# Will this change to a Trainium2 kernel pass its check?

The kernel runs 3 model parts in a row (gemma1b, dsv2, olmo1) on the 8 cores of one Trainium2 chip. It is written with Tile and Bass and kept as a source tree under src/, which a build step joins into one file. The check builds it, runs it in the instruction-level simulator with the race detector on, and compares the outputs with a reference. The source before the change passes.

## The change

~~~diff
--- a/src/dsv2/layer.py
+++ b/src/dsv2/layer.py
@@ -7,39 +7,27 @@
     loads = {name: (w, rows(env, name)) for w, name in ((m.wkv, "w_kv"), (m.wq, "w_q"), (m.lift, "w_lift"))}
     loads["w_o"] = pieces(m.wo, rows(env, "w_o"), (1,))
     return loads
-def fold(nc, s, m, c, w, k, freed, pool=False):
+def fold(nc, s, m, c, w, k, freed):
     g = lambda k: gain(c, "dsv2_g_a")[:, k : k + 1]
     if k + G < TILES:
         term = m.wtmp[:, k % 2, : w.shape[2]]
-        line, engine = (s.pool, nc.gpsimd) if pool else (s.act, nc.scalar)
         if k - 2 in freed:
-            engine.wait_ge(s.dve.sem, freed[k - 2])
-        if pool:
-            made = line.up(nc.gpsimd.tensor_scalar(term, w[:, k + G, :], g(k + G), None, ALU.mult))
-        else:
-            made = line.up(nc.scalar.activation(term, w[:, k + G, :], ACT.Copy, scale=g(k + G)))
-        nc.vector.wait_ge(line.sem, made)
+            nc.scalar.wait_ge(s.dve.sem, freed[k - 2])
+        nc.vector.wait_ge(s.act.sem, s.act.up(nc.scalar.activation(term, w[:, k + G, :], ACT.Copy, scale=g(k + G))))
         freed[k] = s.dve.up(nc.vector.scalar_tensor_tensor(w[:, k, :], w[:, k, :], g(k), term, ALU.mult, ALU.add))
     else:
         freed[k] = s.dve.up(nc.vector.tensor_scalar(w[:, k, :], w[:, k, :], g(k), None, ALU.mult))
-def fold_kv(env, m, tiles):
-    freed = {}
-    return (m.wkv, m.wtmp, env.c.gain), lambda s, i: [fold(env.nc, s, m, env.c, m.wkv, k, freed) for k in tiles(i)]
-def fold_q(env, m, tiles):
-    freed, nc = {}, env.nc
-    def work(s, i):
-        ks = tiles(i)
-        for k in ks:
-            fold(nc, s, m, env.c, m.wq, k, freed, pool=k % 2)
-        part = slice(ks[0], ks[-1] + 1)
-        nc.gpsimd.wait_ge(s.dve.sem, freed[ks[-1]])
-        q = m.wq[:, part, :].rearrange("p k (h e) -> p k h e", h=2)[:, :, :, 128:192]
-        s.pool.up(nc.gpsimd.tensor_copy(m.wqr[:, part, :].rearrange("p k (h e) -> p k h e", h=2), q))
-    return (m.wq, m.wqr, m.wtmp, env.c.gain), work
-def pack_kv(env, m):
+def folding(env, m, q, kv):
+    work = lambda w, tiles, freed: lambda s, i: [fold(env.nc, s, m, env.c, w, k, freed) for k in tiles(i)]
+    return (m.wq, m.wkv, m.wtmp, env.c.gain), work(m.wq, q, {}), work(m.wkv, kv, {})
+def pack(env, m):
+    nc = env.nc
     with env.lanes.section("dsv2.pack", [m.wkv, m.wkr]) as s:
         kv = m.wkv[:, :G, 512:576].unsqueeze(2).to_broadcast([128, G, 2, 64])
-        s.pool.up(env.nc.gpsimd.tensor_copy(m.wkr[:].rearrange("p k (r e) -> p k r e", r=2), kv))
+        s.pool.up(nc.gpsimd.tensor_copy(m.wkr[:].rearrange("p k (r e) -> p k r e", r=2), kv))
+    with env.lanes.section("dsv2.pack", [m.wq, m.wqr]) as s:
+        q = m.wq[:, :G, :].rearrange("p k (h e) -> p k h e", h=2)[:, :, :, 128:192]
+        s.pool.up(nc.gpsimd.tensor_copy(m.wqr[:].rearrange("p k (h e) -> p k h e", h=2), q))
 def lift_loads(env, m):
     out = []
     for name, tensors in (("w_gate", (m.gate0, m.gate1)), ("w_up", (m.up0, m.up1))):
--- a/src/dsv2/queries.py
+++ b/src/dsv2/queries.py
@@ -1,12 +1,12 @@
 from src.common import norms
 from src.common.consts import ACT, ALU
 from src.dsv2.config import FOLDED, GEMMA_TILES as G, SCALE, TILES
-ORDER = ((0, 1, 2), (2, 0, 1))
+ORDER = (2, 0, 1)
 def products(env, m, half):
     nc, b = env.nc, env.banks
     y = (m.yall0, m.yall1)[half]
     with env.lanes.section("dsv2.queries", [y, m.wq, m.wqr, *b[:3]]) as s:
-        for n in ORDER[half]:
+        for n in ORDER:
             for j in range(y.shape[2]):
                 k = FOLDED * half + j
                 w = m.wqr[:, k, :] if n == 2 else m.wq[:, k, 192 * n : 192 * n + 128]
--- a/src/gemma1b/ffn.py
+++ b/src/gemma1b/ffn.py
@@ -25,14 +25,14 @@
     with env.lanes.section("gemma.ffn", uses) as s:
         s.warm()
         moving = lambda k: m.hall0[:, :, k, :] if k < SPLIT else m.hall1[:, :, k - SPLIT, :]
-        ready = _lift(nc, s, m, b[0:6], TILES_ROWS, m.hida, moving, 8 * FIRST, SPLIT)
+        ready = _lift(nc, s, m, b[0:6], TILES_ROWS, m.hida, moving, 8 * FIRST, SPLIT, lambda i: other[1](s, i))
         s.release(m.hall0, m.hall1, m.gate, m.up0, m.up1, m.act, *b[:3])
         out = ffn.in_halves(SPLIT, m.parta0, m.parta1)
-        _lower(nc, s, m, b[3:7], range(TILES), m.hida, out, ready, 8 * FIRST, (SPLIT, m.parta0, m.parta1), lambda i: other[1](s, i))
-def lift_piece(env, m, first, last, banks=(0, 1, 2), other=((), None)):
+        _lower(nc, s, m, b[3:7], range(TILES), m.hida, out, ready, 8 * FIRST, (SPLIT, m.parta0, m.parta1), lambda i: other[2](s, i))
+def lift_piece(env, m, first, last, banks=(0, 1, 2)):
     nc, lanes, b = env.nc, env.lanes, [env.banks[i] for i in banks]
-    with lanes.section("gemma.lift", [m.hallc, m.gate, m.up0, m.up1, m.act, m.hidb, *b[: min(3, last - first)], *other[0]]) as s:
-        _lift(nc, s, m, b[0:3], TILES_ROWS[first:last], m.hidb, lambda k: m.hallc[:, :, k, :], 8 * (OWN - FIRST), between=other[1] and (lambda i: other[1](s, i)))
+    with lanes.section("gemma.lift", [m.hallc, m.gate, m.up0, m.up1, m.act, m.hidb, *b[: min(3, last - first)]]) as s:
+        _lift(nc, s, m, b[0:3], TILES_ROWS[first:last], m.hidb, lambda k: m.hallc[:, :, k, :], 8 * (OWN - FIRST))
 def lower_piece(env, m, first, last):
     nc, lanes, b = env.nc, env.lanes, env.banks
     with lanes.section("gemma.lower", [m.hidb, (m.down0, m.down1)[first // SPLIT], (m.down0, m.down1)[(last - 1) // SPLIT], m.partb, *b[3 : 3 + min(3, last - first)]]) as s:
--- a/src/schedule.py
+++ b/src/schedule.py
@@ -90,10 +90,11 @@
     stream.gate()
     down0, down1 = g_layer.lower_loads(env, g)
     more = d_layer.attention_loads(env, d)
-    stream.run((down0, [more["w_kv"]], down1, [more["w_q"]], [more["w_lift"]]))
+    stream.run(([more["w_q"]], down0, [more["w_kv"]], down1, [more["w_lift"]]))
     d_ffn.prepare(env, d.gate0, d.gate1, d.up0)
     d_keys.prepare(env, d)
-    g_ffn.first(env, g, d_layer.fold_kv(env, d, lambda i: [i] if i < 5 else range(5, 9) if i == 8 else []))
+    q, kv = {3: (0, 1), 4: (2, 3), 5: (4, 5), 6: (6, 7, 8)}, {4: (0,), 5: (1,), 6: (2,), 7: (3,), 8: range(4, 9)}
+    g_ffn.first(env, g, d_layer.folding(env, d, lambda i: q.get(i, ()), lambda i: kv.get(i, ())))
 def dsv2_attention(env, d, g, o):
     nc, tc, stream = env.nc, env.tc, env.stream
     lifts = d_layer.lift_loads(env, d)
@@ -104,7 +105,7 @@
         stream.gate()
         more = d_layer.attention_loads(env, d)
         stream.batch(lifts[0])
-        d_layer.pack_kv(env, d)
+        d_layer.pack(env, d)
         g_ffn.lift_piece(env, g, 0, 4)
         nc.scalar.preload_act_table_set(LOG_EXP)
         g_fold.run(env, g, False, d.y0a)
@@ -116,10 +117,11 @@
         stream.gate()
         stream.run((more["w_o"], *([load] for load in lifts[1:3])))
         nc.scalar.preload_act_table_set(GELU)
-        g_ffn.lift_piece(env, g, 4, 7, (3, 4, 0), d_layer.fold_q(env, d, lambda i: ((0, 1, 2), (3, 4, 5), (6, 7, 8))[i]))
+        g_ffn.lift_piece(env, g, 4, 7, banks=(3, 4, 0))
         d_ffn.prepare(env, d.up1)
         d_ffn.prepare_lower(env, d)
-        stream.batch(lifts[3])
+        k = o_layer.loads(env, o)["k"]
+        stream.run(([lifts[3]], k[:1], k[1:2], k[2:3], k[3:]))
         nc.scalar.preload_act_table_set(LOG_EXP)
         d_queries.squares(env, d)
         d_queries.products(env, d, 0)
@@ -142,6 +144,8 @@
         r.gather(3, d.h2a[:])
         g_ffn.lower_piece(env, g, 0, 9)
         d_attn_out.run(env, d, True)
+        stream.gate()
+        stream.batch(*d_layer.lower_loads(env, d)[0])
         r.gather(4, d.h2b[:])
         r.scatter(5, g.partb[:])
         stream.arrival(env.lanes, d.hall2b, g.arrived)
@@ -149,14 +153,13 @@
 def dsv2_ffn(env, d, o):
     stream = env.stream
     stream.gate()
-    stream.run(d_layer.lower_loads(env, d))
     more = o_layer.loads(env, o)
-    for loads in (more["k"][:2], more["k"][2:], more["qkv"][:1], more["qkv"][1:], more["v"], more["wo"]):
-        stream.batch(*loads)
+    stream.run((d_layer.lower_loads(env, d)[1], more["qkv"][:1], more["qkv"][1:], more["v"], more["wo"]))
     d_ffn.lift(env, d)
+    o_cache.run(env, o, 0)
+    o_cache.run(env, o, 1, banks=(3, 4, 7))
     d_ffn.pack_more(env, d)
-    d_ffn.lift_piece(env, d, 0, 2)
-    d_ffn.lift_piece(env, d, 2, 4)
+    d_ffn.lift_piece(env, d, 0, 1)
     d_ffn.lower(env, d)
 def tail(env, g, d, o, outs):
     nc, tc = env.nc, env.tc
@@ -164,22 +167,23 @@
     into = [d.sumsa[:], o.hall[:], o.mixall[:], d.sumsb0[:], d.sumsb1[:], o.res[:], y0[:], y1[0][:], y1[1][:], o.rows[:]]
     with Round(tc, into) as r:
         r.scatter(0, d.parta[:])
-        d_ffn.lift_piece(env, d, 4, 6)
+        d_ffn.lift_piece(env, d, 1, 3)
         nc.scalar.preload_act_table_set(LOG_EXP)
         g_fold.start(env, g, True)
         d_fold.first(env, d)
-        o_cache.run(env, o, 0)
+        o_cache.run(env, o, 2)
         o_entry.start(env, o, d.y1t)
-        o_cache.run(env, o, 1, banks=(3, 4, 5))
+        o_cache.run(env, o, 3, banks=(3, 4, 5))
         o_entry.finish(env, o)
         r.gather(1, o.h[:])
         r.scatter(5, d.y1t[:, :, 0:6].rearrange("p (s n) t -> p s n t", s=8))
-        o_cache.run(env, o, 2)
         g_fold.finish(env, g, True, env.c.y0t)
-        o_cache.run(env, o, 3, banks=(3, 4, 5))
+        nc.scalar.preload_act_table_set(SILU)
+        d_ffn.lift_piece(env, d, 3, 6)
         g_output.rows(env, g)
         g_output.own(env, g, y0)
         r.to_rank0(6, g.nat[:48, :], g_output.place(y0))
+        nc.scalar.preload_act_table_set(LOG_EXP)
         d_ffn.lower_piece(env, d, 0, 8)
         r.scatter(3, d.partb0[:])
         on_rank0(tc, lambda: g_output.store(env, y0, outs[0]))
~~~

## Review

The diff moves o_layer.loads "k" and the first of d_layer.lower_loads earlier in src/schedule.py and the w_q load to the front of its stream.run. Which stream gates, rounds and sections stand around these moved loads in src/schedule.py, lines 80 to 159?

~~~text
$ cat -n src/schedule.py | sed -n '80,159p'
80	        stream.gate()
81	        stream.run(([lifts[1]], [lifts[2]]))
82	        g_attn_out.run(env, g)
83	        r.gather(3, g.h20[:])
84	        r.gather(4, g.h21[:])
85	        r.gather(5, g.h2c[:])
86	        stream.sent(env.lanes, [g.pause, g.pause, g.pause])
87	        setup.fill_rest(nc, env.lanes, env.arena, env.c, t)
88	def gemma_ffn(env, g, d):
89	    stream = env.stream
90	    stream.gate()
91	    down0, down1 = g_layer.lower_loads(env, g)
92	    more = d_layer.attention_loads(env, d)
93	    stream.run((down0, [more["w_kv"]], down1, [more["w_q"]], [more["w_lift"]]))
94	    d_ffn.prepare(env, d.gate0, d.gate1, d.up0)
95	    d_keys.prepare(env, d)
96	    g_ffn.first(env, g, d_layer.fold_kv(env, d, lambda i: [i] if i < 5 else range(5, 9) if i == 8 else []))
97	def dsv2_attention(env, d, g, o):
98	    nc, tc, stream = env.nc, env.tc, env.stream
99	    lifts = d_layer.lift_loads(env, d)
100	    with Round(tc, [g.sumsa0[:], g.sumsa1[:], d.yall0[:], d.yall1[:], d.latall[:]]) as r:
101	        r.scatter(0, g.parta0[:])
102	        r.scatter(1, g.parta1[:])
103	        stream.sent(env.lanes)
104	        stream.gate()
105	        more = d_layer.attention_loads(env, d)
106	        stream.batch(lifts[0])
107	        d_layer.pack_kv(env, d)
108	        g_ffn.lift_piece(env, g, 0, 4)
109	        nc.scalar.preload_act_table_set(LOG_EXP)
110	        g_fold.run(env, g, False, d.y0a)
111	        r.gather(2, d.y0a[:, :FOLDED, :])
112	        r.gather(3, d.y0a[:, FOLDED:, :])
113	        d_latent.run(env, d)
114	        r.gather(4, d.lat[:])
115	        stream.sent(env.lanes, [g.pause])
116	        stream.gate()
117	        stream.run((more["w_o"], *([load] for load in lifts[1:3])))
118	        nc.scalar.preload_act_table_set(GELU)
119	        g_ffn.lift_piece(env, g, 4, 7, (3, 4, 0), d_layer.fold_q(env, d, lambda i: ((0, 1, 2), (3, 4, 5), (6, 7, 8))[i]))
120	        d_ffn.prepare(env, d.up1)
121	        d_ffn.prepare_lower(env, d)
122	        stream.batch(lifts[3])
123	        nc.scalar.preload_act_table_set(LOG_EXP)
124	        d_queries.squares(env, d)
125	        d_queries.products(env, d, 0)
126	        d_keys.rotary(env, d)
127	        d_queries.products(env, d, 1)
128	        d_queries.turn(env, d)
129	        d_keys.run(env, d)
130	    env.nc.gpsimd.tensor_copy(env.c.y0t[:, :, :OWN], d.y0a[:])
131	    d_scores.run(env, d)
132	def dsv2_out(env, d, g, o):
133	    stream = env.stream
134	    with Round(env.tc, [d.sumsx[:], d.sums0[:], d.sums1[:], d.hall2a[:], d.hall2b[:], g.sumsb[:]]) as r:
135	        d_mix.start(env, d)
136	        r.scatter(0, d.partx[:])
137	        d_mix.products(env, d, 0)
138	        r.scatter(1, d.part0[:])
139	        d_mix.products(env, d, 1)
140	        r.scatter(2, d.part1[:])
141	        d_attn_out.run(env, d, False)
142	        r.gather(3, d.h2a[:])
143	        g_ffn.lower_piece(env, g, 0, 9)
144	        d_attn_out.run(env, d, True)
145	        r.gather(4, d.h2b[:])
146	        r.scatter(5, g.partb[:])
147	        stream.arrival(env.lanes, d.hall2b, g.arrived)
148	        env.nc.scalar.preload_act_table_set(SILU)
149	def dsv2_ffn(env, d, o):
150	    stream = env.stream
151	    stream.gate()
152	    stream.run(d_layer.lower_loads(env, d))
153	    more = o_layer.loads(env, o)
154	    for loads in (more["k"][:2], more["k"][2:], more["qkv"][:1], more["qkv"][1:], more["v"], more["wo"]):
155	        stream.batch(*loads)
156	    d_ffn.lift(env, d)
157	    d_ffn.pack_more(env, d)
158	    d_ffn.lift_piece(env, d, 0, 2)
159	    d_ffn.lift_piece(env, d, 2, 4)
~~~

The lines show stream.run, stream.batch, stream.gate, stream.sent and stream.arrival around the moved loads; the diff puts the first of lower_loads before r.gather(4). What do gate, run and batch in src/common/stream.py wait on, and which queue carries the loads?

~~~text
$ cat -n src/common/stream.py | sed -n '1,75p'
1	class Stream:
2	    DEPTH = 8
3	    def __init__(self, tc):
4	        self.tc, self.turn = tc, 0
5	        self.sems = [tc.alloc_semaphore(f"stream{i}") for i in range(self.DEPTH)]
6	        self.lines = {name: tc.alloc_semaphore(name) for name in ("pace", "left")}
7	        self.counts, self.last, self.need = dict.fromkeys(self.lines, 0), "pace", None
8	    def tick(self):
9	        self._tick(self.tc.nc.tensor, "pace")
10	    def _tick(self, engine, name):
11	        engine.nop().then_inc(self.lines[name], 1)
12	        self.counts[name] += 1
13	        self.last = name
14	    def sent(self, lanes, pause=()):
15	        with lanes.section("sent", list(pause[:1])) as s:
16	            s.pool.up(self.tc.nc.gpsimd.nop())
17	            for t in pause:
18	                self.tc.nc.gpsimd.wait_ge(s.pool.sem, s.pool.n)
19	                s.pool.up(self.tc.nc.gpsimd.memset(t[:], 0.0))
20	            self._tick(self.tc.nc.gpsimd, "left")
21	    def arrival(self, lanes, tensor, scratch):
22	        with lanes.section("arrival", [tensor, scratch]) as s:
23	            got = s.pool.up(self.tc.nc.gpsimd.tensor_copy(scratch[0:1, 0:1], tensor[0:1, 0, 0, 0:1]))
24	            self.tc.nc.gpsimd.wait_ge(s.pool.sem, got)
25	            self._tick(self.tc.nc.gpsimd, "left")
26	    def gate(self, ahead=False):
27	        name = "pace" if ahead else self.last
28	        self.need = self.lines[name], self.counts[name] + ahead
29	    def batch(self, *loads, queue=None):
30	        queue = queue or self.tc.nc.sync
31	        sem = self.sems[self.turn % self.DEPTH]
32	        loads = list(loads)
33	        tensors = list({id(load[0]): load[0] for load in loads}.values())
34	        with self.tc.tile_critical(name=f"load{self.turn}", done={(sem, 16 * len(loads)): [t[:] for t in tensors]}):
35	            if self.need:
36	                queue.wait_ge(*self.need)
37	                self.need = None
38	            for tensor, source, *dst in loads:
39	                queue.dma_start(dst[0] if dst else tensor[:], source).then_inc(sem, 16)
40	        self.turn += 1
41	    def run(self, batches):
42	        for loads in batches:
43	            self.batch(*loads)
44	def pieces(tensor, source, cuts, dst=None):
45	    dst = tensor[:] if dst is None else dst
46	    edges = [0, *cuts, source.shape[1]]
47	    return [(tensor, source[:, a:z, :], dst[:, a:z, :]) for a, z in zip(edges, edges[1:])]
~~~

A batch waits on a gate count only once, on the sync queue unless a queue is named, and the eight stream semaphores are reused by turn. Open hazards: load targets overlapping live tiles, semaphore reuse, gate order. The diff's d and o tiles need offsets: what does src/dsv2/plan.py set?

~~~text
$ cat -n src/dsv2/plan.py | sed -n '1,60p'
1	from src.common.arena import BF16, CONST, F32, WEIGHT as W, WORK as A
2	TABLE = {
3	    "wkv": (W + 69312, [128, 16, 576], BF16),
4	    "wq": (W + 87744, [128, 16, 384], BF16),
5	    "wqr": (W + 100032, [128, 9, 128], BF16),
6	    "lift": (W + 104128, [128, 4, 512], BF16),
7	    "wo": (W + 108224, [128, 2, 2048], BF16),
8	    "gate0": (W + 116480, [128, 5568], BF16),
9	    "gate1": (W + 127616, [128, 5568], BF16),
10	    "up0": (W, [128, 5568], BF16),
11	    "up1": (W + 11136, [128, 5568], BF16),
12	    "down0": (W + 22272, [128, 6, 1024], BF16),
13	    "down1": (W + 34560, [128, 6, 1024], BF16),
14	    "wkr": (A + 25152, [128, 9, 128], BF16),
15	    "wtmp": (A + 39712, [128, 2, 576], F32),
16	    "y0a": (CONST + 5536, [128, 9, 32], BF16),
17	    "yall0": (W + 138752, [128, 8, 5, 32], BF16),
18	    "yall1": (W + 141312, [128, 8, 4, 32], BF16),
19	    "sqall": (W + 143360, [128, 9, 256], BF16),
20	    "rsq": (A + 53952, [128, 2], F32),
21	    "xga": (A + 13280, [128, 16, 6], F32),
22	    "xgb": (A + 13664, [128, 16, 26], F32),
23	    "sq": (A + 15328, [128, 9, 32], BF16),
24	    "sqa": (A + 15328, [128, 16, 6], BF16),
25	    "sqb": (A + 15520, [128, 16, 26], BF16),
26	    "lv": (A + 13280, [128, 4, 256], BF16),
27	    "rs": (A + 17376, [128, 32], F32),
28	    "lat": (A + 17504, [128, 5, 32], BF16),
29	    "latg": (A + 17824, [128, 4, 32], F32),
30	    "lsq": (A + 18336, [128, 4, 32], BF16),
31	    "lrs": (A + 18592, [128, 32], F32),
32	    "mixa": (A + 18720, [128, 2, 48], BF16),
33	    "mixb": (A + 18912, [128, 2, 208], BF16),
34	    "latall": (A + 29920, [128, 8, 5, 32], BF16),
35	    "q": (A + 32480, [128, 3, 256], BF16),
36	    "kn": (A + 34016, [128, 2, 256], BF16),
37	    "kr": (A + 16352, [128, 2, 256], BF16),
38	    "v": (A + 36064, [128, 2, 256], BF16),
39	    "t": (A + 47008, [128, 2, 256], F32),
40	    "kt": (A + 20736, [128, 2, 256], F32),
41	    "sm": (W + 146944, [128, 4, 256], F32),
42	    "st": (A + 53888, [128, 16], F32),
43	    "p": (W + 138752, [128, 4, 256], BF16),
44	    "inv": (W + 140800, [128, 2, 256], F32),
45	    "pt": (W + 144896, [128, 2, 2, 256], BF16),
46	    "partx": (A + 37088, [128, 8, 16, 6], BF16),
47	    "part0": (A + 38624, [128, 8, 8, 26], BF16),
48	    "part1": (A + 41952, [128, 8, 8, 26], BF16),
49	    "sumsx": (A + 22848, [128, 8, 16, 6], BF16),
50	    "sums0": (A + 24384, [128, 8, 8, 26], BF16),
51	    "sums1": (A + 27712, [128, 8, 8, 26], BF16),
52	    "x1": (A + 32480, [128, 16, 32], F32),
53	    "h2a": (A + 16352, [128, 16, 6], BF16),
54	    "h2b": (A + 16544, [128, 16, 26], BF16),
55	    "hall2a": (A + 3328, [128, 8, 16, 6], BF16),
56	    "hall2b": (A + 4864, [128, 8, 16, 26], BF16),
57	    "ha": (A + 17504, [128, 16, 48], BF16),
58	    "hb0": (A + 37088, [128, 8, 208], BF16),
59	    "hb1": (A + 40416, [128, 8, 208], BF16),
60	    "act": (A + 34560, [128, 3, 208], F32),
~~~

The plan puts wtmp at A+39712 with two slots, which the diff's folding gives to both wq and wkv with separate empty freed dictionaries. Hazard: kv term k=0 may overwrite q's slot unread. In src/gemma1b/ffn.py, in which order does first call _lift and _lower?

~~~text
$ cat -n src/gemma1b/ffn.py | sed -n '1,60p'
1	from src.common import ffn
2	from src.common.consts import ACT
3	from src.gemma1b.config import FIRST, HIDDEN_TILES, LATE, OWN, SPLIT, TILES
4	TILES_ROWS = [(i, rows) for i, (_, rows) in enumerate(HIDDEN_TILES)]
5	AT = [at for at, _ in HIDDEN_TILES]
6	ROWS = [rows for _, rows in HIDDEN_TILES]
7	def _lift(nc, s, m, banks, tiles, hid, moving, columns, split=0, between=None):
8	    return ffn.lift(
9	        nc, s, banks, tiles, TILES,
10	        lambda i, k: m.gate[:, k, AT[i] : AT[i] + ROWS[i]],
11	        lambda i, k: m.up0[:, k, AT[i] : AT[i] + ROWS[i]] if k < LATE else m.up1[:, k - LATE, AT[i] : AT[i] + ROWS[i]],
12	        moving,
13	        ACT.Gelu_apprx_tanh, lambda i: m.act[:, i, :], lambda i: hid[: ROWS[i], i, :], columns, split, between=between,
14	    )
15	def _lower(nc, s, m, banks, outs, hid, out, ready, columns, halves=None, between=None):
16	    down = lambda n, k: m.down0[: ROWS[k], k, 128 * n : 128 * n + 128] if n < SPLIT else m.down1[: ROWS[k], k, 128 * (n - SPLIT) : 128 * (n - SPLIT) + 128]
17	    ffn.lower(
18	        nc, s, banks, outs, len(ROWS), down,
19	        lambda k: hid[: ROWS[k], k, :], ready,
20	        out, columns, lambda bank: bank.rearrange("p (c t) -> p c t", c=8), halves, between,
21	    )
22	def first(env, m, other):
23	    nc, b = env.nc, env.banks
24	    uses = [m.hall0, m.hall1, m.gate, m.up0, m.up1, m.down0, m.down1, m.act, m.hida, m.parta0, m.parta1, *b[:7], *other[0]]
25	    with env.lanes.section("gemma.ffn", uses) as s:
26	        s.warm()
27	        moving = lambda k: m.hall0[:, :, k, :] if k < SPLIT else m.hall1[:, :, k - SPLIT, :]
28	        ready = _lift(nc, s, m, b[0:6], TILES_ROWS, m.hida, moving, 8 * FIRST, SPLIT)
29	        s.release(m.hall0, m.hall1, m.gate, m.up0, m.up1, m.act, *b[:3])
30	        out = ffn.in_halves(SPLIT, m.parta0, m.parta1)
31	        _lower(nc, s, m, b[3:7], range(TILES), m.hida, out, ready, 8 * FIRST, (SPLIT, m.parta0, m.parta1), lambda i: other[1](s, i))
32	def lift_piece(env, m, first, last, banks=(0, 1, 2), other=((), None)):
33	    nc, lanes, b = env.nc, env.lanes, [env.banks[i] for i in banks]
34	    with lanes.section("gemma.lift", [m.hallc, m.gate, m.up0, m.up1, m.act, m.hidb, *b[: min(3, last - first)], *other[0]]) as s:
35	        _lift(nc, s, m, b[0:3], TILES_ROWS[first:last], m.hidb, lambda k: m.hallc[:, :, k, :], 8 * (OWN - FIRST), between=other[1] and (lambda i: other[1](s, i)))
36	def lower_piece(env, m, first, last):
37	    nc, lanes, b = env.nc, env.lanes, env.banks
38	    with lanes.section("gemma.lower", [m.hidb, (m.down0, m.down1)[first // SPLIT], (m.down0, m.down1)[(last - 1) // SPLIT], m.partb, *b[3 : 3 + min(3, last - first)]]) as s:
39	        _lower(nc, s, m, b[3:6], range(first, last), m.hidb, lambda n: m.partb[:, :, n, :], (), 8 * (OWN - FIRST))
~~~

The plan gave offsets for d tiles, with no end times. The diff issues o's k loads and the first of d's lower loads earlier, so the other tiles on those bytes matter. Which tiles does every plan place in the WEIGHT region, and at which offsets?

~~~text
$ grep -rnE '\((W|WEIGHT)( \+ [0-9]+)?, \[|^    "(k|qkv|v|wo|down0|down1|partb|parta|up1|gate)[0-9ab]*": ' src
src/olmo1/plan.py:4:    "v": (W + 46848, [128, 96, 128], BF16),
src/olmo1/plan.py:5:    "wq": (W + 96000, [128, 16, 256], BF16),
src/olmo1/plan.py:6:    "wk": (W + 104192, [128, 16, 256], BF16),
src/olmo1/plan.py:7:    "wv": (W + 138752, [128, 16, 256], BF16),
src/olmo1/plan.py:8:    "wo0": (W + 112384, [128, 8, 256], BF16),
src/olmo1/plan.py:9:    "wo1": (W + 146944, [128, 8, 256], BF16),
src/gemma1b/plan.py:3:    "wk": (W, [128, 9, 256], BF16),
src/gemma1b/plan.py:4:    "wv": (W + 4608, [128, 9, 256], BF16),
src/gemma1b/plan.py:5:    "wq": (W + 9216, [128, 9, 256], BF16),
src/gemma1b/plan.py:6:    "wo": (W + 13824, [128, 2, 1152], BF16),
src/gemma1b/plan.py:7:    "gate": (W + 22080, [128, 9, 864], BF16),
src/gemma1b/plan.py:8:    "up0": (W + 37632, [128, 7, 864], BF16),
src/gemma1b/plan.py:9:    "up1": (W + 49728, [128, 2, 864], BF16),
src/gemma1b/plan.py:10:    "down0": (W + 53184, [128, 7, 640], BF16),
src/gemma1b/plan.py:11:    "down1": (W + 62144, [128, 7, 512], BF16),
src/gemma1b/plan.py:23:    "xq": (W + 69312, [128, 2, 1152], BF16),
src/gemma1b/plan.py:24:    "sqq": (W + 73920, [128, 9, 192], BF16),
src/gemma1b/plan.py:27:    "v": (A + 43168, [128, 3, 256], BF16),
src/gemma1b/plan.py:33:    "pause": (W + 79744, [128, 1024], BF16),
src/gemma1b/plan.py:59:    "parta0": (A + 6912, [128, 8, 5, 32], BF16),
src/gemma1b/plan.py:60:    "parta1": (A + 9472, [128, 8, 4, 32], BF16),
src/gemma1b/plan.py:61:    "partb": (A, [128, 8, 9, 16], BF16),
src/dsv2/plan.py:3:    "wkv": (W + 69312, [128, 16, 576], BF16),
src/dsv2/plan.py:4:    "wq": (W + 87744, [128, 16, 384], BF16),
src/dsv2/plan.py:5:    "wqr": (W + 100032, [128, 9, 128], BF16),
src/dsv2/plan.py:6:    "lift": (W + 104128, [128, 4, 512], BF16),
src/dsv2/plan.py:7:    "wo": (W + 108224, [128, 2, 2048], BF16),
src/dsv2/plan.py:8:    "gate0": (W + 116480, [128, 5568], BF16),
src/dsv2/plan.py:9:    "gate1": (W + 127616, [128, 5568], BF16),
src/dsv2/plan.py:10:    "up0": (W, [128, 5568], BF16),
src/dsv2/plan.py:11:    "up1": (W + 11136, [128, 5568], BF16),
src/dsv2/plan.py:12:    "down0": (W + 22272, [128, 6, 1024], BF16),
src/dsv2/plan.py:13:    "down1": (W + 34560, [128, 6, 1024], BF16),
src/dsv2/plan.py:17:    "yall0": (W + 138752, [128, 8, 5, 32], BF16),
src/dsv2/plan.py:18:    "yall1": (W + 141312, [128, 8, 4, 32], BF16),
src/dsv2/plan.py:19:    "sqall": (W + 143360, [128, 9, 256], BF16),
src/dsv2/plan.py:38:    "v": (A + 36064, [128, 2, 256], BF16),
src/dsv2/plan.py:41:    "sm": (W + 146944, [128, 4, 256], F32),
src/dsv2/plan.py:43:    "p": (W + 138752, [128, 4, 256], BF16),
src/dsv2/plan.py:44:    "inv": (W + 140800, [128, 2, 256], F32),
(44 lines in all)
~~~

The plans show d.wkv at W+69312, d.wq at W+87744, d.wqr at W+100032, and olmo1's v at W+46848. In src/gemma1b/ffn.py, first calls _lift before _lower. Which tiles do o_layer.loads' four k loads name in src/olmo1?

~~~text
$ grep -rnE '"k[0-9a-z]*"|\.k[0-9]?\b|"hall"|def loads|pieces\(' src/olmo1
src/olmo1/layer.py:2:def loads(env, m):
src/olmo1/layer.py:7:        "k": [(t, k[:, CHUNK * i : CHUNK * i + CHUNK, :]) for i, t in enumerate((m.k0, m.k1, m.k2, m.k3))],
src/olmo1/plan.py:16:    "hall": (A + 13280, [128, 8, 16, 6], BF16),
src/olmo1/cache.py:5:    keys = (m.k0, m.k1, m.k2, m.k3)[chunk]
src/olmo1/scores.py:7:    keys = (m.k0, m.k1, m.k2, m.k3)
~~~

The loads of k name four tiles, k0 to k3, from src/olmo1/layer.py:7, but no placement was printed for them. If one lies on d.wq or d.wqr bytes, the queries that follow in src/schedule.py:125-129 are at risk. Which offsets do they have in src/olmo1/plan.py?

~~~text
$ cat -n src/olmo1/plan.py | sed -n '1,40p'
1	from src.common.arena import BF16, F32, WEIGHT as W, WORK as A
2	TABLE = {
3	    **{f"k{i}": (W + 71424 + 6144 * i, [128, 24, 128], BF16) for i in range(4)},
4	    "v": (W + 46848, [128, 96, 128], BF16),
5	    "wq": (W + 96000, [128, 16, 256], BF16),
6	    "wk": (W + 104192, [128, 16, 256], BF16),
7	    "wv": (W + 138752, [128, 16, 256], BF16),
8	    "wo0": (W + 112384, [128, 8, 256], BF16),
9	    "wo1": (W + 146944, [128, 8, 256], BF16),
10	    "mean": (A + 3264, [128, 6], F32),
11	    "cen": (A + 2496, [128, 16, 6], F32),
12	    "cg": (A + 2880, [128, 16, 6], F32),
13	    "sq": (A + 20320, [128, 16, 6], BF16),
14	    "rs": (A + 20704, [128, 8], F32),
15	    "h": (A + 20512, [128, 16, 6], BF16),
16	    "hall": (A + 13280, [128, 8, 16, 6], BF16),
17	    "qk": (A + 14816, [128, 192], BF16),
18	    "turned": (A + 15200, [128, 192], F32),
19	    "qr": (A + 15968, [128, 192], BF16),
20	    "vt": (A + 16352, [128, 96], F32),
21	    "prod": (A + 16736, [128, 96], F32),
22	    "s": (A + 17120, [128, 96], F32),
23	    "st": (A + 17504, [128, 16], F32),
24	    "p": (A + 17568, [128, 128], BF16),
25	    "inv": (A + 17824, [128, 96], F32),
26	    "pt": (A + 18336, [128, 96], BF16),
27	    "new": (A + 18528, [128, 128], F32),
28	    "t": (A + 19040, [128, 96], F32),
29	    "mix": (A + 19424, [128, 2, 48], BF16),
30	    "mixall": (A + 52256, [128, 8, 2, 48], BF16),
31	    "res": (A + 30400, [128, 8, 2, 6], BF16),
32	    "yt": (A + 30592, [128, 96], BF16),
33	    "rows": (A + 7424, [128, 1792], BF16),
34	    "y": (A + 31296, [128, 256], BF16),
35	}
~~~

The plan puts k2 at W+83712 and k3 at W+89856, each 6144 bytes by the stride, so both reach into d.wq (W+87744, 12288 bytes), while schedule.py:125 and 127 read wq after the new k loads. How does src/common/arena.py place a tile and treat one that overlaps?

~~~text
$ grep -rnE . src/common/arena.py
1:from types import SimpleNamespace
2:from concourse import mybir
3:BF16, F32 = mybir.dt.bfloat16, mybir.dt.float32
4:CONST, WORK, WEIGHT, END = 0, 7616, 61696, 212800
5:class Arena:
6:    def __init__(self, nc, stack):
7:        self.nc = nc
8:        self.base = -(-nc.sbuf_base // 64) * 64
9:        self.slab = stack.enter_context(nc.sbuf_tensor("arena", [128, END // 4], F32, align_bytes=64))
10:        assert nc.sbuf_base - self.base >= END, (nc.sbuf_base, self.base)
11:        self.banks = [stack.enter_context(nc.psum_tensor(f"bank{i}", [128, 512], F32)) for i in range(8)]
12:    def lay(self, prefix, table):
13:        out = {}
14:        for name, (at, shape, dtype) in table.items():
15:            size = 2 if dtype == BF16 else 4
16:            for n in shape[1:]:
17:                size *= n
18:            assert at % 32 == 0 and at + size <= END, (prefix, name, at, size)
19:            out[name] = self.nc.alloc_sbuf_tensor_at(f"{prefix}_{name}", shape, dtype, offset=self.base + at)
20:        return SimpleNamespace(**out)
21:def half(bank):
22:    return bank[:, :].bitcast(BF16)
~~~

The arena file lays raw tensors at fixed offsets, with nothing there that refuses an overlap. So k2 and k3 would replace wq before products reads it, unless the library refuses or orders it. In lib/concourse, where are tile_critical and overlap or release of raw tensors defined?

~~~text
$ grep -rnE 'def (tile_critical|.*overlap|.*release|.*critical)|[Oo]verlap(s|ping)?.*(tensor|tile|address|read)|uninit|another tensor|stale' lib/concourse
(library or docs, not printed)
~~~

The grep pointed to lib/concourse/tile_rust.pyi:847-849 for tile_critical and its data waits, and to lib/concourse/timeline_sim.py:176 for a flag on unwritten reads. What do tile_rust.pyi lines 830 to 895 say about how a critical section with done orders accesses to raw memory?

~~~text
$ cat -n lib/concourse/tile_rust.pyi | sed -n '825,895p'
(library or docs, not printed)
~~~

The stub lines 825-895 gave the done signature and no rule for overlapped raw memory. The open question is whether Tile orders by address and whether the simulator reports a read of bytes that another tensor overwrote. Which lines in docs speak of alloc_sbuf_tensor_at, overlapping raw tensors or reads of another tensor's bytes?

~~~text
$ grep -rnE 'alloc_sbuf_tensor_at|[Oo]verlapping|same (bytes|memory|address)|by address|belongs? to|other tensor|another (tensor|tile)|overwritten|[Uu]nwritten|bad read' docs
(library or docs, not printed)
~~~

The docs grep pointed to docs/trainium-docs/programming-models/02-tile.md:154: tensors that alloc_sbuf_tensor_at put on shared bytes under different names count as aliases, unless the kernel builds its own SBTensorHandle for one, and outside a section's body and at its edges Tile orders their accesses as it would overlapping ones of a single tensor. What do lines 140 to 180 there say happens when one alias is read after another was written?

~~~text
$ cat -n docs/trainium-docs/programming-models/02-tile.md | sed -n '130,185p'
(library or docs, not printed)
~~~

Line 154 of 02-tile.md, in the list for sections with done=, gives the order between aliases outside a section's body and at its edges; lines 140-180 name no refusal for reading one after the other was written. So k2 and k3 likely load first and products reads later. Still open: whether the simulator reports that read or compares wrong outputs, and the wtmp order. What does the check print?

## Verdict

1. The change loads w_q first, folds wq and wkv inside g_ffn.first, packs wqr and wkr afterwards, and loads k0 to k3 beside lifts[3], ahead of d_queries.products.
2. Before, the k loads stood in dsv2_ffn (src/schedule.py:153-155), behind both products calls (lines 125 and 127).
3. Placement: wq occupies W+87744 to 87744 + 16*384*2 = 100032. k2 occupies W+83712 to 83712 + 24*128*2 = 89856, and k3 W+89856 to 96000 (src/olmo1/plan.py:3). One wq tile is 384*2 = 768 bytes, so the two cover wq tiles 0 to 9 and part of 10.
4. The diff's products still reads m.wq[:, k, 192*n ...] for n below 2, after those loads. wqr, from W+100032, lies above k3. k0 to k2 also cross wkv, whose later readers were not followed.
5. The batch behind a Stream.gate (src/common/stream.py:26-40) waits for one earlier count, which cannot cover later readers. With the alias order at the edges of sections (02-tile.md:154), the order is likely fold, k load, products. That likely leaves no race on wq, but the bytes are k's by then.
6. Open: wtmp is shared by two freed dictionaries, and the common lift and lower code was not read; stream semaphore reuse has Tile's counting at 02-tile.md:157; the early lower loads were not checked against other tiles.
7. The wq overwrite weighs most: products reads bytes that are now k2's and k3's. The simulator likely reports that read; otherwise the outputs would be wrong.

Forecast: bad read.

## The check

~~~text
tile_stack_gemma1b_dsv2_olmo1.py: 48 modules, 1851 lines
E   concourse.bass_interp.WorkerFailure: Worker process crashed during simulation: 2 (exit code 1), 4 (exit code 1), 7 (exit code 1)
E   Worker 2 raised RuntimeError: Attempt to read data for sbuf tensor timed_kernel/dsv2_wq_177 (id: 90) accessed memory that's potentially conflicting with
E     - timed_kernel/olmo_k2_247 (debug: Some(OpDebugInfo(OpDebugInfoData { op_name: None, tensorizer_id: None, filename: Some("tile_stack_gemma1b_dsv2_olmo1.py"), lineno: Some(22), bass_funcname: Some("common_arena__Arena.lay"), kernel_name: Some("test_tile_stack_gemma1b_dsv2_olmo1:timed_kernel"), 
E    [len(self.mem_ids) = 205]
E   caused by RuntimeError: in instruction I-1677: OpDebugInfo(OpDebugInfoData { op_name: None, tensorizer_id: None, filename: Some("tile_stack_gemma1b_dsv2_olmo1.py"), lineno: Some(753), bass_funcname: Some("dsv2_queries__products"), kernel_name: Some("test_tile_stack_gemma1b_dsv2_olmo1:timed_kernel"), 
E   (The other workers' errors are in this exception's `raised`, and on stderr.)
1 failed
~~~

## Finding the cause

The check printed that products (dsv2_queries) read dsv2_wq whose bytes belong to olmo_k2, as the offsets gave. Under k0 to k2 lie also wkv at W+69312 and gemma's xq, sqq and pause; the cure needs the readers of wkv. Which lines of src/ use wkv, wkr, wq, wqr or pause, and in which files?

~~~text
$ grep -rnE '\.(wkv|wkr|wq|wqr|pause)\b' src
src/olmo1/layer.py:8:        "qkv": [(m.wq, rows("w_q")), (m.wk, rows("w_k")), (m.wv, rows("w_v"))],
src/olmo1/token.py:5:    uses = [m.hall, m.wq, m.wk, m.wv, m.qk, m.turned, m.qr, m.vt, m.prod, c.turn64, c.gain, *b[:3]]
src/olmo1/token.py:8:        for i, w in enumerate((m.wq, m.wk, m.wv)):
src/gemma1b/queries.py:6:    uses = [m.xgq, m.sqq, m.wq, m.qprod, m.qraw, m.qsq, m.qt, m.rq, c.ones, c.gain, c.eps, c.csq, b[6], b[1], b[3]]
src/gemma1b/queries.py:12:                last = nc.tensor.matmul(bank[:, :Q], m.wq[:, k, 128 * part : 128 * part + 128], m.xgq[:, k, :], start=k == 0, stop=k == TILES - 1)
src/gemma1b/layer.py:6:    return (m.wk, runs("w_k")), (m.wq, runs("w_q")), (m.wv, runs("w_v")), (m.wo, rows(env, "w_o"))
src/schedule.py:86:        stream.sent(env.lanes, [g.pause, g.pause, g.pause])
src/schedule.py:116:        stream.sent(env.lanes, [g.pause])
src/dsv2/latent.py:7:    uses = [m.y0a, m.sq, m.rs, m.wkv, m.wkr, m.lat, m.latg, m.lsq, m.lrs, c.ones, c.gain, c.eps, b[5], b[6], b[7]]
src/dsv2/latent.py:14:                w = m.wkv[:, k, 128 * n : 128 * n + 128] if n < L else m.wkr[:, k, :]
src/dsv2/queries.py:8:    with env.lanes.section("dsv2.queries", [y, m.wq, m.wqr, *b[:3]]) as s:
src/dsv2/queries.py:12:                w = m.wqr[:, k, :] if n == 2 else m.wq[:, k, 192 * n : 192 * n + 128]
src/dsv2/layer.py:7:    loads = {name: (w, rows(env, name)) for w, name in ((m.wkv, "w_kv"), (m.wq, "w_q"), (m.lift, "w_lift"))}
src/dsv2/layer.py:22:    return (m.wq, m.wkv, m.wtmp, env.c.gain), work(m.wq, q, {}), work(m.wkv, kv, {})
src/dsv2/layer.py:25:    with env.lanes.section("dsv2.pack", [m.wkv, m.wkr]) as s:
src/dsv2/layer.py:26:        kv = m.wkv[:, :G, 512:576].unsqueeze(2).to_broadcast([128, G, 2, 64])
src/dsv2/layer.py:27:        s.pool.up(nc.gpsimd.tensor_copy(m.wkr[:].rearrange("p k (r e) -> p k r e", r=2), kv))
src/dsv2/layer.py:28:    with env.lanes.section("dsv2.pack", [m.wq, m.wqr]) as s:
src/dsv2/layer.py:29:        q = m.wq[:, :G, :].rearrange("p k (h e) -> p k h e", h=2)[:, :, :, 128:192]
src/dsv2/layer.py:30:        s.pool.up(nc.gpsimd.tensor_copy(m.wqr[:].rearrange("p k (h e) -> p k h e", h=2), q))
~~~

wkv has its last printed reads in src/dsv2/latent.py:14, run before the k loads, so no printed matmul reads wkv after k0 and k1 are loaded, while wq is read in queries.py:12. The wtmp order between q and kv terms stayed open. Where does src/common/ffn.py call between, and what does scalar wait on?

~~~text
$ grep -rnE . src/common/ffn.py
1:from src.common.consts import ALU
2:def lift(nc, s, banks, tiles, depth, gate, up, moving, act_fn, act, hidden, columns, split=0, tick=None, between=None):
3:    pe, sc, dve = s.pe, s.act, s.dve
4:    ring, counts, fulls = 3 if split else len(banks), [], {}
5:    def products(bank, at, w, m, ks):
6:        for k in ks:
7:            last = nc.tensor.matmul(bank[: w(m, k).shape[-1], at : at + columns], w(m, k), moving(k), start=k == 0, stop=k == depth - 1)
8:        return last
9:    if split:
10:        for ks in (range(split), range(split, depth)):
11:            for i, (m, _) in enumerate(tiles[:ring]):
12:                products(banks[2 * i], 0, gate, m, ks)
13:                last = products(banks[2 * i + 1], 0, up, m, ks)
14:                if ks[-1] == depth - 1:
15:                    fulls[i] = pe.up(last)
16:                elif i == 0 and tick:
17:                    tick()
18:    for i, (m, rows) in enumerate(tiles):
19:        wide = split and i < ring
20:        bank, second = (banks[2 * i], banks[2 * i + 1]) if wide else (banks[i % ring],) * 2
21:        at = 0 if wide else 256
22:        if not wide:
23:            if i >= ring:
24:                nc.tensor.wait_ge(dve.sem, counts[i - ring])
25:            products(bank, 0, gate, m, range(depth))
26:            fulls[i] = pe.up(products(bank, 256, up, m, range(depth)))
27:        if between:
28:            between(i)
29:        nc.scalar.wait_ge(pe.sem, fulls[i])
30:        if i >= ring:
31:            nc.scalar.wait_ge(dve.sem, counts[i - ring])
32:        lit = sc.up(nc.scalar.activation(act(i % ring)[:rows, :columns], bank[:rows, :columns], act_fn))
33:        nc.vector.wait_ge(sc.sem, lit)
34:        counts.append(dve.up(nc.vector.tensor_tensor(hidden(m), act(i % ring)[:rows, :columns], second[:rows, at : at + columns], ALU.mult)))
35:    return counts
36:def lower(nc, s, banks, outs, depth, down, hidden, ready, out, columns, view, halves=None, between=None):
37:    pe, sc, dve = s.pe, s.act, s.dve
38:    ring, freed, last_of = len(banks), [], {}
39:    def product(i, n, k):
40:        return nc.tensor.matmul(banks[i % ring][:, :columns], down(n, k), hidden(k), start=k == 0, stop=k == depth - 1)
(75 lines in all)
~~~

The other question on the cure is the point after which wq is free. The grep names src/dsv2/queries.py:8 and 12 among the uses of wq and wqr. What does the rest of that file do after products, and does anything there read wq again?

~~~text
$ cat -n src/dsv2/queries.py | sed -n '1,60p'
1	from src.common import norms
2	from src.common.consts import ACT, ALU
3	from src.dsv2.config import FOLDED, GEMMA_TILES as G, SCALE, TILES
4	ORDER = (2, 0, 1)
5	def products(env, m, half):
6	    nc, b = env.nc, env.banks
7	    y = (m.yall0, m.yall1)[half]
8	    with env.lanes.section("dsv2.queries", [y, m.wq, m.wqr, *b[:3]]) as s:
9	        for n in ORDER:
10	            for j in range(y.shape[2]):
11	                k = FOLDED * half + j
12	                w = m.wqr[:, k, :] if n == 2 else m.wq[:, k, 192 * n : 192 * n + 128]
13	                last = nc.tensor.matmul(b[n][:, :256], w, y[:, :, j, :], start=k == 0, stop=k == G - 1)
14	        s.pe.up(last)
15	def squares(env, m):
16	    with env.lanes.section("dsv2.squares", [m.yall0, m.yall1, m.sqall]) as s:
17	        for y, tiles in ((m.yall0, slice(0, FOLDED)), (m.yall1, slice(FOLDED, G))):
18	            s.act.up(norms.squares(env.nc, m.sqall[:, tiles, :].rearrange("p k (c j) -> p c k j", c=8), y[:]))
19	def _roots(env, s, m, bank):
20	    nc, c = env.nc, env.c
21	    for q in range(2):
22	        for k in range(G):
23	            twice = k + G < TILES
24	            last = nc.tensor.matmul(bank[:, q : q + 1], m.sqall[:, k, 128 * q : 128 * q + 128], c.weights2[:, twice : twice + 1], start=k == 0, stop=k == G - 1)
25	    return s.pe.up(last)
26	def turn(env, m):
27	    nc, c, b = env.nc, env.c, env.banks
28	    uses = [m.q, m.t, m.sqall, m.rsq, c.turn32, c.cos2, c.sin2, c.weights2, c.eps, *b[:4], b[7]]
29	    with env.lanes.section("dsv2.turn", uses) as s:
30	        pe, act, dve, pool = s.pe, s.act, s.dve, s.pool
31	        wide, order = (lambda ap: ap.rearrange("p (c j) -> p c j", c=8)), (lambda ap: ap.rearrange("p (j c) -> p c j", c=8))
32	        got = act.up(nc.scalar.activation(m.q[:, 2, :], b[2][:, :256], ACT.Copy, scale=SCALE))
33	        sums = _roots(env, s, m, b[7])
34	        nc.tensor.wait_ge(act.sem, got)
35	        swapped = pe.up(nc.tensor.matmul(b[3][:, :256], c.turn32[:, :], m.q[:, 2, :], start=True, stop=True))
36	        nc.gpsimd.wait_ge(act.sem, got)
37	        with_cos = pool.up(nc.gpsimd.tensor_tensor(wide(m.t[:, 0, :]), wide(m.q[:, 2, :]), order(c.cos2[:]), ALU.mult))
38	        nc.vector.wait_ge(pe.sem, swapped)
39	        t = dve.up(nc.vector.tensor_tensor(wide(m.t[:, 1, :]), wide(b[3][:, :256]), order(c.sin2[:]), ALU.mult))
40	        for n in (0, 1):
41	            act.up(nc.scalar.activation(m.q[:, n, :], b[n][:, :256], ACT.Copy, scale=SCALE))
42	        root = norms.root(nc, s, m.rsq[:], b[7][:, 0:2], c.eps[:, 4:5], (pe, sums), scale=1.0 / 2048)
43	        nc.vector.wait_ge(dve.sem, t)
44	        nc.vector.wait_ge(pool.sem, with_cos)
45	        dve.up(nc.vector.tensor_tensor(m.q[:, 2, :], m.t[:, 0, :], m.t[:, 1, :], ALU.add))
46	        s.free(act, root, m.rsq)
~~~

Lift calls between(i) ahead of the activation and vector multiply of tile i, so q's folds precede counts[6] on vector; products is where queries.py reads wq, and turn names neither wq nor wqr. In lower, which waits stand on scalar before the kv terms that reuse wtmp?

~~~text
$ cat -n src/common/ffn.py | sed -n '36,75p'
36	def lower(nc, s, banks, outs, depth, down, hidden, ready, out, columns, view, halves=None, between=None):
37	    pe, sc, dve = s.pe, s.act, s.dve
38	    ring, freed, last_of = len(banks), [], {}
39	    def product(i, n, k):
40	        return nc.tensor.matmul(banks[i % ring][:, :columns], down(n, k), hidden(k), start=k == 0, stop=k == depth - 1)
41	    early = outs[: ring - 1] if ready else ()
42	    for i, n in enumerate(early):
43	        for k in range(depth - 1):
44	            if i == 0:
45	                nc.tensor.wait_ge(dve.sem, ready[min(max(k, 2), depth - 2)])
46	            product(i, n, k)
47	    for i, n in enumerate(outs):
48	        if i >= ring:
49	            line, count = freed[i - ring]
50	            nc.tensor.wait_ge(line.sem, count)
51	        if i == 0 and ready:
52	            nc.tensor.wait_ge(dve.sem, ready[depth - 1])
53	        for k in range(depth - 1 if i < len(early) else 0, depth):
54	            last = product(i, n, k)
55	        full, bank = pe.up(last), banks[i % ring]
56	        if i % 2:
57	            nc.vector.wait_ge(pe.sem, full)
58	            freed.append((dve, dve.up(nc.vector.tensor_copy(out(n), view(bank[:, :columns])))))
59	        else:
60	            nc.scalar.wait_ge(pe.sem, full)
61	            freed.append((sc, sc.up(nc.scalar.copy(out(n), view(bank[:, :columns])))))
62	        last_of[freed[-1][0]] = freed[-1][1]
63	        if halves and n in (halves[0] - 1, outs[-1]):
64	            for line, count in last_of.items():
65	                s.free(line, count, halves[1] if n < halves[0] else halves[2])
66	        if between:
67	            between(i)
68	def in_halves(split, first, second):
69	    return lambda n: first[:, :, n, :] if n < split else second[:, :, n - split, :]
70	def fold(nc, pe, ident, into, parts, tick=None):
71	    for r in range(8):
72	        last = nc.tensor.matmul(into, ident[:, :], parts(r), start=r == 0, stop=r == 7)
73	        if tick and r == 0:
74	            tick()
75	    return pe.up(last)
~~~

In lower, scalar's copy at i=0 waits on the matmul that waits on ready[depth - 1], later on vector than q's last fold, so the wtmp reuse is ordered. o_cache.run for chunks 0 and 1 also moved ahead. Which o and d tiles does src/olmo1/cache.py write, and on which banks?

~~~text
$ grep -rnE . src/olmo1/cache.py
1:from src.common.arena import half
2:from src.olmo1.config import CHUNK
3:def run(env, m, chunk, banks=(0, 1, 2)):
4:    nc, c, b = env.nc, env.c, [env.banks[i] for i in banks]
5:    keys = (m.k0, m.k1, m.k2, m.k3)[chunk]
6:    with env.lanes.section("olmo.cache", [keys, c.ident, *b]) as s:
7:        pe, act, dve = s.pe, s.act, s.dve
8:        freed = []
9:        for g, at in enumerate(range(0, CHUNK, 8)):
10:            bank = half(b[g % len(b)])
11:            if g >= len(b):
12:                line, count = freed[g - len(b)]
13:                nc.tensor.wait_ge(line.sem, count)
14:            for i in range(8):
15:                end = nc.tensor.transpose(bank[:, 128 * i : 128 * i + 128], keys[:, at + i, :], c.ident[:, :])
16:            full = pe.up(end)
17:            dst = keys[:, at : at + 8, :].rearrange("p n e -> p (n e)")
18:            if (g + chunk) % 2:
19:                nc.vector.wait_ge(pe.sem, full)
20:                freed.append((dve, dve.up(nc.vector.tensor_copy(dst, bank))))
21:            else:
22:                nc.scalar.wait_ge(pe.sem, full)
23:                freed.append((act, act.up(nc.scalar.copy(dst, bank))))
~~~

The cache code writes its own key chunk in place and listed banks, so chunks 0 and 1 name no d tile. A late k2 and k3 load would make the sync queue wait for products. Where is class Round in src/, and which lines issue work on the sync engine there?

~~~text
$ grep -rnE 'class Round|nc\.sync|\bsync\b|EngineType\.SP|\.tick\(|gate\(|handshake' src
src/olmo1/output.py:24:    env.nc.sync.dma_start(rows[:, :, 0:256], m.y[:SEQS, :])
src/olmo1/output.py:25:    env.nc.sync.dma_start(rows[:, :, 256:], m.rows[:SEQS, :])
src/gemma1b/output.py:13:    env.nc.sync.dma_start(place(every)(0), m.nat[:OWN, :])
src/gemma1b/output.py:16:        env.nc.sync.dma_start(out[at : at + 96, :], every[at : at + 96, :])
src/schedule.py:54:    pid = nc.sync.partition_id()
src/schedule.py:67:        stream.gate()
src/schedule.py:80:        stream.gate()
src/schedule.py:90:    stream.gate()
src/schedule.py:105:        stream.gate()
src/schedule.py:117:        stream.gate()
src/schedule.py:147:        stream.gate()
src/schedule.py:155:    stream.gate()
src/common/stream.py:26:    def gate(self, ahead=False):
src/common/stream.py:30:        queue = queue or self.tc.nc.sync
src/common/setup.py:49:    nc.sync.dma_start(t.turns[:], t.tables[:, :])
src/common/setup.py:50:    nc.sync.dma_start(c.pos[:, 0:2], t.where[:, 0:2])
src/common/setup.py:54:            nc.sync.dma_start(t.grow2[at : at + rows, :], ins[name].rearrange("(r d) -> r d", d=128))
src/common/setup.py:57:        nc.sync.dma_start(t.grow2[row : row + 1, :].rearrange("p (r d) -> p r d", r=2), twice)
src/common/setup.py:59:        nc.sync.dma_start(t.cs2[:, i, :, :], ins["dsv2_" + name].rearrange("(q p) d -> p q d", p=128))
src/common/exchange.py:4:class Round:
src/common/exchange.py:38:    for arm in tc.SwitchCoreId(engines=[mybir.EngineType.SP], n=128):
src/dsv2/output.py:13:    env.nc.sync.dma_start(out[:, HALF * half : HALF * half + HALF], every[half][:, :])
~~~

src/common/exchange.py:4 holds Round, and its line 38 opens an SP switch; the grep printed no sync DMA inside that file. So two batches can wait on the sync queue for products. The patch leaves k0 and k1 early and puts k2 and k3 behind the second products call. Does the check then pass?

The message names dsv2_wq, read in dsv2_queries products, on bytes written through olmo_k2. src/dsv2/plan.py puts wq at W+87744 to W+100032; src/olmo1/plan.py:3 puts k2 at W+83712 to W+89856 and k3 at W+89856 to W+96000. The change's line stream.run(([lifts[3]], k[:1], k[1:2], k[2:3], k[3:])) in src/schedule.py stands ahead of both products calls. So products reads k2's bytes in wq; k3 would likely do the like for the later tiles. k0 and k1 end at W+83712, below wq, and lie inside wkv, whose matmul reader in src/dsv2/latent.py:14 runs before.

~~~diff
--- a/src/schedule.py
+++ b/src/schedule.py
@@ -121,12 +121,13 @@
         d_ffn.prepare(env, d.up1)
         d_ffn.prepare_lower(env, d)
         k = o_layer.loads(env, o)["k"]
-        stream.run(([lifts[3]], k[:1], k[1:2], k[2:3], k[3:]))
+        stream.run(([lifts[3]], k[:1], k[1:2]))
         nc.scalar.preload_act_table_set(LOG_EXP)
         d_queries.squares(env, d)
         d_queries.products(env, d, 0)
         d_keys.rotary(env, d)
         d_queries.products(env, d, 1)
+        stream.run((k[2:3], k[3:]))
         d_queries.turn(env, d)
         d_keys.run(env, d)
     env.nc.gpsimd.tensor_copy(env.c.y0t[:, :, :OWN], d.y0a[:])
~~~

The check likely passes: products reads wq before k2 and k3 are loaded over it, and both chunks still arrive ahead of their caching in tail. The remaining risk is a conflict from the earlier load of the first lower weights or from the moved lift pieces, which were not checked fully.

~~~text
tile_stack_gemma1b_dsv2_olmo1.py: 48 modules, 1852 lines
Relative error of output 0 in the simulator: 4.981e-03
Relative error of output 1 in the simulator: 6.575e-03
Relative error of output 2 in the simulator: 7.441e-03
1 passed
~~~

The fix was run again with one part left out at a time (lines of the changed kernel):
- src/schedule.py:124: needed; without it: E   concourse.bass_interp.WorkerFailure: Worker process crashed during simulation: 1 (exit code 1), 2 (exit code 1), 4 (exit code 1), 5 (exit code 1), 7 (exit code 1)
- src/schedule.py:130: needed; without it: E   AssertionError: relative error 1.600338e-01 > 2e-2 in output 2

## Why

In the changed src/schedule.py, one stream.run loaded k0 to k3 ahead of both d_queries.products calls, which read d.wq. src/dsv2/plan.py places wq at W+87744 to W+100032; by src/olmo1/plan.py:3, k2 covers W+83712 to W+89856 and k3 W+89856 to W+96000, so both overlap wq. The check stopped in products at a read of dsv2_wq potentially conflicting with olmo_k2. With the k2 and k3 loads moved behind the second products call, and k0 and k1 left early, the check passed; with either part of the patch left out it failed. The message names k2 and both loads moved together, so the runs do not isolate k3's share.

In these runs, loading k2 and k3 over wq before products had read it failed, while the patched version, which loaded them only behind both products calls, passed.

Read before the verdict: src/schedule.py:80-159, src/common/stream.py:1-75, src/dsv2/plan.py:1-60, src/gemma1b/ffn.py:1-60, src/olmo1/plan.py:1-40, lib/concourse/tile_rust.pyi:825-895, docs/trainium-docs/programming-models/02-tile.md:130-185.
